# Will this change to a Trainium2 kernel pass its check?

The kernel runs 3 model parts in a row (loftr, citri, dsdec) on the 8 cores of one Trainium2 chip. It is written with Tile and Bass and kept as a source tree under src/, which a build step joins into one file. The check builds it, runs it in the instruction-level simulator with the race detector on, and compares the outputs with a reference. The source before the change passes.

## The change

~~~diff
--- a/src/citri/out.py
+++ b/src/citri/out.py
@@ -16,8 +16,8 @@
     return n._replace(pe=n.pe + 1, act=n.act + 1)
 def places(k, every):
     return [[(every[96 + 116 * r:212 + 116 * r, :], k.a.y1r[0:116, :]), (every[12 * r:12 * r + 12, :], k.a.y1r[116:128, :])] for r in range(8)]
-def send(k, every, far, sent):
-    exchange.to_rank0(k, places(k, every), (), far, sent)
+def send(k, every, far, sent, ready):
+    exchange.to_rank0(k, places(k, every), ready, far, sent)
 def keep(k, every, own):
     for dst, src in places(k, every)[0]:
         k.nc.sync.dma_start(out=dst, in_=src).then_inc(own, 16)
--- a/src/common/arena.py
+++ b/src/common/arena.py
@@ -14,7 +14,7 @@
     ("ident", [128, 128], BF), ("ones5", [128, 128], BF), ("ones10", [128, 128], BF), ("ones11", [128, 128], BF),
     ("e0", [128, 182], BF), ("edge", [128, 4], F32), ("eps", [128, 2], F32), ("brow", [128, 4, 512], BF),
     ("vr1", [8, 128], BF), ("vr1b", [20, 128], BF), ("vc1", [128, 28], F32), ("vr2", [88, 128], BF), ("vr2b", [57, 128], BF), ("vc2", [128, 145], F32),
-    ("vr3", [32, 128], BF), ("vc3", [128, 32], F32), ("turn", [64, 64], BF), ("dbgt", [2, 72], BF), ("gc", [6, 512], BF), ("cs", [64, 2], F32), ("csb", [64, 2], BF),
+    ("vr3", [32, 128], BF), ("vc3", [128, 32], F32), ("turn", [64, 64], BF), ("gc", [6, 512], BF), ("cs", [64, 2], F32), ("csb", [64, 2], BF),
 ]
 ACT1 = [
     ("x", [128, 2, 512], BF), ("xh", [128, 2, 512], BF), ("st1", [128, 2, 6], F32), ("mv1", [128, 2, 2], F32), ("rs1", [128, 2], F32),
--- a/src/common/exchange.py
+++ b/src/common/exchange.py
@@ -65,18 +65,4 @@
     order = mybir.DependencyInfo(mybir.DependencyClass.Sync, mybir.DependencyReason.DATA)
     k.tc.add_manual_dep(store.ins, send.ins.name, order, reason="behind the send")
     k.tc.no_sync_barrier()
-def debug(k, dbg, loc):
-    pool = k.nc.gpsimd
-    for arm in pool.switch_core_id(n=CHIP_ARMS):
-        rank = arm.logical % 8
-        if rank:
-            pool.remote_sem_update(remote_sem=dbg[rank], local_sem=loc, **target(arm, 0))
-            pool.wait_ge(loc, engines(arm))
-            for j in range(1, 8):
-                pool.nop().then_inc(dbg[j], engines(BY_CORE[j]))
-def debug_wait(k, dbg, engine, e):
-    for j in range(1, 8):
-        engine.wait_ge(dbg[j], engines(BY_CORE[j]))
-        c = 4 * j + 32 * e
-        engine.dma_start(out=k.a.dbgt[:, c:c + 4], in_=k.a.dbgt[:, 64:68]).then_inc(k.small[4], 16)
 
--- a/src/common/kernel.py
+++ b/src/common/kernel.py
@@ -19,7 +19,7 @@
         self.own = [tc.alloc_semaphore(f"own{i}") for i in range(2)]
         self.y0 = tc.nc.dram_tensor("y0_every", [1280, 512], BF)
         self.y1 = tc.nc.dram_tensor("y1_every", [1024, 1024], BF)
-        self.mark = [tc.alloc_semaphore(f"mark{i}") for i in range(14)]
+        self.mark = [tc.alloc_semaphore(f"mark{i}") for i in range(15)]
 def close(k, n, fin):
     nc = k.nc
     for engine, sem, count in ((nc.tensor, k.pe, n.pe), (nc.scalar, k.act, n.act), (nc.vector, k.dve, n.dve), (nc.gpsimd, k.pool, n.pool)):
--- a/src/loftr/out.py
+++ b/src/loftr/out.py
@@ -16,8 +16,8 @@
 def places(k, every):
     return [[(every[96 + 116 * r:212 + 116 * r, :], k.a.y0r[0:116, 0, :]), (every[12 * r:12 * r + 12, :], k.a.y0r[116:128, 0, :]),
                (every[1024 + 32 * r:1056 + 32 * r, :], k.a.y0r[0:32, 1, :])] for r in range(8)]
-def send(k, every, far, sent):
-    exchange.to_rank0(k, places(k, every), (), far, sent)
+def send(k, every, far, sent, ready):
+    exchange.to_rank0(k, places(k, every), ready, far, sent)
 def keep(k, every, own):
     for dst, src in places(k, every)[0]:
         k.nc.sync.dma_start(out=dst, in_=src).then_inc(own, 16)
--- a/src/schedule.py
+++ b/src/schedule.py
@@ -15,7 +15,7 @@
     return k.tc.tile_critical(name=f"section{i}", done=done)
 def first(k):
     with section(k, 0, "01234567", "ident ones5 ones10 ones11 e0 eps edge x vr1 vr1b brow vc1 xh st1 mv1 rs1 hT neg ek kk vv qT sn sd wk wv wq wo "
-                 "vr2 vr2b vc2 gl vr3 gc csb dbgt", (0, 4, k.a.ssend[:])):
+                 "vr2 vr2b vc2 gl vr3 gc csb", (0, 4, k.a.ssend[:])):
         load.start(k)
         n = consts.fixed(k, START)
         k.nc.tensor.wait_ge(k.dve, 1)
@@ -35,20 +35,13 @@
         n = consts.means(k, n)
         n = state.blank(k, n)
         consts.warm(k, 3, 24)
-        k.nc.vector.memset(k.a.dbgt[:], 0.0).then_inc(k.dve, 1)
-        n = n._replace(dve=n.dve + 1)
-        k.dbg = [[k.tc.alloc_semaphore(f"dbg{e}_{j}", fresh=True) for j in range(8)] for e in range(2)]
-        k.loc = [k.tc.alloc_semaphore(f"dloc{e}") for e in range(2)]
-        k.nc.gpsimd.wait_ge(k.mark[0], 4)
-        exchange.debug(k, k.dbg[0], k.loc[0])
         close(k, n, k.fin[0])
     return n
 def second(k, n):
     a = k.a
     with section(k, 1, "01234567", "ident e0 ones5 ones10 eps edge sall sn sd qT neg mixT x brow wo x1b mu1 c1 c1q rs2 h2 gb1 vc1 vc2 diag wmup hid1 wmdown wup "
-                 "wdown wsq wex y0c y0o vr3 vc3 csb cs turn ub mu2 c2 c2q rs3 gb2 hid2 wq3 wkv wuk lat0 lat1 lat2 lat3 lat4 lat5 rot qs qpad latz PT dbgt",
-                 (11, 1, a.h3[:])):
-        exchange.debug_wait(k, k.dbg[0], k.nc.sync, 0)
+                 "wdown wsq wex y0c y0o vr3 vc3 csb cs turn ub mu2 c2 c2q rs3 gb2 hid2 wq3 wkv wuk lat0 lat1 lat2 lat3 lat4 lat5 rot qs qpad latz PT",
+                 (11, 1, a.h3[:]), (10, 1, a.y0r[:])):
         stream.behind(k, 1)
         n = load3.columns(k, n)
         n = mlp.bias(k, n)
@@ -72,26 +65,29 @@
         k.nc.vector.wait_ge(k.dve, n.dve)
         k.nc.vector.nop().then_inc(k.mark[11], 1)
         n = ffn.up(k, n, True)
+        n = out.copy(k, n, r.pe)
+        k.nc.vector.wait_ge(k.dve, n.dve)
+        k.nc.vector.nop().then_inc(k.mark[10], 1)
         stream.run(k, load3.WQ, load3.second(k))
         close(k, n, k.fin[1])
     k.tc.no_sync_barrier()
-    return n, r
-def half(k, n, r):
+    return n
+def half(k, n):
     a = k.a
     ffn.pair(k)
-    with section(k, 7, "01234567", "y0r gb2 h3p hidp psend wup wdown"):
+    with k.tc.tile_critical(name="rows0", done={(k.mark[9], 1): [k.y0[:, :], a.y0r[:]]}):
+        out.send(k, k.y0, k.far[0], k.sent[0], ())
+        k.nc.gpsimd.nop().then_inc(k.mark[9], 1)
+    k.tc.no_sync_barrier()
+    with section(k, 7, "01234567", "gb2 h3p hidp psend wup wdown"):
         n = ffn.up(k, n, False)
-        n = out.copy(k, n, r.pe)
         n = ffn.partial(k, n)
         close(k, n, k.fin[7])
     k.tc.no_sync_barrier()
     ffn.parts(k, n)
-    with section(k, 8, "01234567", "ident ones5 y0o vc2 hid2 precv wdown yT ysum ysb wsq wuk wukT lat0 lat1 lat2 latT dbgt", (1, 3, a.e2s[:])):
+    with section(k, 8, "01234567", "ident ones5 y0o vc2 hid2 precv wdown yT ysum ysb wsq wuk wukT lat0 lat1 lat2 latT", (1, 3, a.e2s[:])):
         n = ffn.down(k, n)
         n = gate.squeeze(k, n, k.mark[1])
-        k.nc.gpsimd.wait_ge(k.mark[1], 3)
-        exchange.debug(k, k.dbg[1], k.loc[1])
-        exchange.debug_wait(k, k.dbg[1], k.nc.sync, 1)
         n = cache.keys(k, n)
         n = cache.latents(k, n, 0, ((3, 5, 7), (4, 6, 1)), ((k.act, n.act), (k.dve, n.dve)))
         consts.warm(k, 0, 20)
@@ -149,18 +145,15 @@
     n = first(k)
     state.gather(k)
     stream.release(k)
-    n, r = second(k, n)
-    n = half(k, n, r)
+    n = second(k, n)
+    n = half(k, n)
     gate.gather(k)
     stream.release(k)
-    with k.tc.tile_critical(name="rows", done={(k.mark[10], 1): [k.y0[:, :], k.a.y0r[:]]}):
-        out.send(k, k.y0, k.far[0], k.sent[0])
-        k.nc.gpsimd.nop().then_inc(k.mark[10], 1)
     n = third(k, n)
     query3.scatter(k)
     stream.release(k)
-    with k.tc.tile_critical(name="rows", done={(k.mark[13], 1): [k.y1[:, :], k.a.y1r[:]]}):
-        out2.send(k, k.y1, k.far[1], k.sent[1])
+    with k.tc.tile_critical(name="rows1", done={(k.mark[13], 1): [k.y1[:, :], k.a.y1r[:]]}):
+        out2.send(k, k.y1, k.far[1], k.sent[1], ((k.dve, n.dve + 1),))
         k.nc.gpsimd.nop().then_inc(k.mark[13], 1)
     n = fourth(k, n)
     with k.tc.tile_critical(name="landed", done={(k.mark[8], 1): [k.y0[:, :], k.a.y0r[:]]}):
@@ -168,10 +161,10 @@
         exchange.landed(k, k.y0, k.far[0], 3, (k.own[0], 48), k.mark[8])
     sent = ffn3.gather_mix(k)
     exchange.store(k, k.y0, k.outs[0], sent)
-    with section(k, 4, "4", "wo3 mixall y1r", (5, 1, k.a.os[:]), (9, 1, k.y1[:, :])):
+    with section(k, 4, "4", "wo3 mixall y1r", (5, 1, k.a.os[:]), (14, 1, k.y1[:, :])):
         n = ffn3.oproj(k, n, k.mark[5])
         out2.keep(k, k.y1, k.own[1])
-        exchange.landed(k, k.y1, k.far[1], 2, (k.own[1], 32), k.mark[9])
+        exchange.landed(k, k.y1, k.far[1], 2, (k.own[1], 32), k.mark[14])
         close(k, n, k.fin[4])
     ffn3.gather_o(k)
     stream.release(k)
@@ -186,7 +179,6 @@
     with section(k, 6, "014", "hidall wdown3 fall fs xn y2T y2r ident"):
         n = d = ffn3.down(k, n)
         final.send(k, d)
-        k.nc.gpsimd.wait_ge(k.small[4], 240)
         k.nc.gpsimd.wait_ge(k.sent[3], 48)
         n = final.total(k, n)
         close(k, n, k.fin[6])
~~~

## Review

Nothing has been printed yet beyond the change itself, which moves the y0 send earlier, adds a ready argument and drops the debug semaphores. What order of sections and marks does src/schedule.py set through section 1 before the change?

~~~text
$ cat -n src/schedule.py | sed -n '1,80p'
1	from src.citri import conv, ffn, gate
2	from src.citri import load as load2
3	from src.citri import norm as norm2
4	from src.citri import out as out2
5	from src.common import consts, exchange, softmax, stream
6	from src.common.kernel import CLOSERS, START, close
7	from src.dsdec import attend, cache, final, latent
8	from src.dsdec import ffn as ffn3
9	from src.dsdec import load as load3
10	from src.dsdec import query as query3
11	from src.dsdec.config import SCALE
12	from src.loftr import kv, load, mlp, norm, oproj, out, query, state
13	def section(k, i, banks, names, *ready, rows=None):
14	    done = {(k.fin[i], CLOSERS): k.a.pick(names, banks) + ([rows[:, :]] if rows else [])} | {(k.mark[m], value): [tensor] for m, value, tensor in ready}
15	    return k.tc.tile_critical(name=f"section{i}", done=done)
16	def first(k):
17	    with section(k, 0, "01234567", "ident ones5 ones10 ones11 e0 eps edge x vr1 vr1b brow vc1 xh st1 mv1 rs1 hT neg ek kk vv qT sn sd wk wv wq wo "
18	                 "vr2 vr2b vc2 gl vr3 gc csb dbgt", (0, 4, k.a.ssend[:])):
19	        load.start(k)
20	        n = consts.fixed(k, START)
21	        k.nc.tensor.wait_ge(k.dve, 1)
22	        consts.warm(k, 3, 60)
23	        n = h = norm.first(k, n)
24	        n = p = kv.project(k, n, 0, h)
25	        n = h = norm.second(k, n)
26	        n = kv.counts(k, n)
27	        n = kv.activate(k, n, 0, p.pe)
28	        n = p = kv.project(k, n, 1, h)
29	        n = kv.activate(k, n, 1, p.pe)
30	        n = kv.state(k, n, k.mark[0])
31	        n = query.project(k, n)
32	        n = load2.taps(k, n)
33	        n = load2.columns(k, n)
34	        n = load.columns(k, n)
35	        n = consts.means(k, n)
36	        n = state.blank(k, n)
37	        consts.warm(k, 3, 24)
38	        k.nc.vector.memset(k.a.dbgt[:], 0.0).then_inc(k.dve, 1)
39	        n = n._replace(dve=n.dve + 1)
40	        k.dbg = [[k.tc.alloc_semaphore(f"dbg{e}_{j}", fresh=True) for j in range(8)] for e in range(2)]
41	        k.loc = [k.tc.alloc_semaphore(f"dloc{e}") for e in range(2)]
42	        k.nc.gpsimd.wait_ge(k.mark[0], 4)
43	        exchange.debug(k, k.dbg[0], k.loc[0])
44	        close(k, n, k.fin[0])
45	    return n
46	def second(k, n):
47	    a = k.a
48	    with section(k, 1, "01234567", "ident e0 ones5 ones10 eps edge sall sn sd qT neg mixT x brow wo x1b mu1 c1 c1q rs2 h2 gb1 vc1 vc2 diag wmup hid1 wmdown wup "
49	                 "wdown wsq wex y0c y0o vr3 vc3 csb cs turn ub mu2 c2 c2q rs3 gb2 hid2 wq3 wkv wuk lat0 lat1 lat2 lat3 lat4 lat5 rot qs qpad latz PT dbgt",
50	                 (11, 1, a.h3[:])):
51	        exchange.debug_wait(k, k.dbg[0], k.nc.sync, 0)
52	        stream.behind(k, 1)
53	        n = load3.columns(k, n)
54	        n = mlp.bias(k, n)
55	        n = norm2.bias(k, n)
56	        n = conv.diagonals(k, n, range(8))
57	        n = state.total(k, n)
58	        n = query.mix(k, n)
59	        n = o = oproj.run(k, n)
60	        n = mlp.norm(k, n)
61	        n = mlp.up(k, n)
62	        n = load3.turn(k, n)
63	        n = mlp.down(k, n)
64	        stream.run(k, load.WMUP, load.weights(k, "w_mup", "w_mdown"))
65	        stream.run(k, load2.WUP, load2.second(k, o.pe))
66	        n = conv.edges(k, n)
67	        load3.latent(k)
68	        n = c = conv.run(k, n)
69	        n = r = out.turn(k, n)
70	        n = load3.blank(k, n)
71	        n = norm2.run(k, n, c.pe)
72	        k.nc.vector.wait_ge(k.dve, n.dve)
73	        k.nc.vector.nop().then_inc(k.mark[11], 1)
74	        n = ffn.up(k, n, True)
75	        stream.run(k, load3.WQ, load3.second(k))
76	        close(k, n, k.fin[1])
77	    k.tc.no_sync_barrier()
78	    return n, r
79	def half(k, n, r):
80	    a = k.a
~~~

Those lines gave the order through section 1: out.turn at line 69 precedes norm2.run and ffn.up, and mark 11 is raised at line 73. What follows from half on, in particular in section 3, which stands behind the y1 send?

~~~text
$ cat -n src/schedule.py | sed -n '79,158p'
79	def half(k, n, r):
80	    a = k.a
81	    ffn.pair(k)
82	    with section(k, 7, "01234567", "y0r gb2 h3p hidp psend wup wdown"):
83	        n = ffn.up(k, n, False)
84	        n = out.copy(k, n, r.pe)
85	        n = ffn.partial(k, n)
86	        close(k, n, k.fin[7])
87	    k.tc.no_sync_barrier()
88	    ffn.parts(k, n)
89	    with section(k, 8, "01234567", "ident ones5 y0o vc2 hid2 precv wdown yT ysum ysb wsq wuk wukT lat0 lat1 lat2 latT dbgt", (1, 3, a.e2s[:])):
90	        n = ffn.down(k, n)
91	        n = gate.squeeze(k, n, k.mark[1])
92	        k.nc.gpsimd.wait_ge(k.mark[1], 3)
93	        exchange.debug(k, k.dbg[1], k.loc[1])
94	        exchange.debug_wait(k, k.dbg[1], k.nc.sync, 1)
95	        n = cache.keys(k, n)
96	        n = cache.latents(k, n, 0, ((3, 5, 7), (4, 6, 1)), ((k.act, n.act), (k.dve, n.dve)))
97	        consts.warm(k, 0, 20)
98	        close(k, n, k.fin[8])
99	    return n
100	def third(k, n):
101	    a = k.a
102	    with section(k, 2, "01234567", "ident ones5 eps e2r sq sqb vc2 gl wex x3f x3 yT y0o y1T y1r x3q xg vc3 r3 r3c ones10 wq3 wkv qn qr turn wukT rot latT rotT "
103	                 "wgate wupg lat3 lat4 lat5", (2, 1, a.kvs[:]), (3, 2, a.qs[:])):
104	        stream.behind(k, 2)
105	        stream.run(k, load3.WGATE, load3.third(k))
106	        n = gate.excite(k, n)
107	        consts.warm(k, 0, 16)
108	        n = gate.forward(k, n)
109	        n = query3.norm(k, n)
110	        n = load3.pads(k, n)
111	        n = q = query3.project(k, n, k.mark[2])
112	        n = query3.absorb(k, n, k.mark[3])
113	        n = o = out2.own(k, n)
114	        n = cache.latents(k, n, 3, ((2, 3, 4), (5, 6, 0)), ((k.act, q.act), (k.dve, q.dve), (k.mark[2], 1), (k.mark[3], 2)))
115	        n = cache.rotary(k, n, (7, 3, 5))
116	        n = out2.turn(k, n, o.dve)
117	        close(k, n, k.fin[2])
118	    return n
119	def fourth(k, n):
120	    with section(k, 3, "01234567", "ident eps qall qpad kvall latn lsq gc krt turn latT rotT latz P smx PT lat0 lat1 lat2 lat3 lat4 lat5 ctxT wuv0 wuv1 wuv2 wuv3 wo3 wupg fall", (4, 1, k.a.mixs[:])):
121	        stream.behind(k, 3)
122	        stream.run(k, load3.WUV, load3.fourth(k))
123	        n = p = attend.pack(k, n)
124	        n = final.blank(k, n)
125	        k.nc.tensor.wait_ge(k.act, p.act)
126	        k.nc.tensor.wait_ge(k.dve, p.dve)
127	        n = a = attend.scores(k, n, 0, 1)
128	        n = b = attend.scores(k, n, 1, 1)
129	        n = latent.run(k, n, k.small[10])
130	        k.nc.tensor.wait_ge(k.dve, n.dve)
131	        n = c = attend.scores(k, n, 0, 0)
132	        n = d = attend.scores(k, n, 1, 0)
133	        shifted = []
134	        for t, counts in enumerate(((a.pe, c.pe), (b.pe, d.pe))):
135	            n = softmax.shift(k, n, attend.spans(k, t), k.a.smx[:, t, :], SCALE, counts)
136	            shifted.append(n.dve)
137	        scaled = []
138	        for t in range(2):
139	            n = w = attend.weights(k, n, t, shifted[t])
140	            n = softmax.divide(k, n, k.a.P[:, t, :], k.a.smx[:, t, :], w.act)
141	            scaled.append(n.dve)
142	        for t in range(2):
143	            n = attend.turn(k, n, t, scaled[t])
144	        n = attend.context(k, n, k.small[10])
145	        n = attend.mix(k, n, k.mark[4])
146	        close(k, n, k.fin[3])
147	    return n
148	def run(k):
149	    n = first(k)
150	    state.gather(k)
151	    stream.release(k)
152	    n, r = second(k, n)
153	    n = half(k, n, r)
154	    gate.gather(k)
155	    stream.release(k)
156	    with k.tc.tile_critical(name="rows", done={(k.mark[10], 1): [k.y0[:, :], k.a.y0r[:]]}):
157	        out.send(k, k.y0, k.far[0], k.sent[0])
158	        k.nc.gpsimd.nop().then_inc(k.mark[10], 1)
~~~

Nothing printed so far shows how exchange.to_rank0 uses its third argument, ready, or on which queue its sends run. What do the functions of src/common/exchange.py do with ready, far, sent and own?

~~~text
$ cat -n src/common/exchange.py | sed -n '1,80p'
1	from concourse import mybir
2	from concourse.libnrt import ArmIdentity
3	from concourse.replica_groups import get_dma_mask_from_physical
4	CHIP_ARMS = 128
5	EVERY = [list(range(8))]
6	def broadcast(tc, *moves):
7	    with tc.collective(replica_groups=EVERY, shared_outs=[dst for dst, _, _ in moves], sems=len(moves)) as cc:
8	        incs = [cc.remote_dma_broadcast_einops(dst, src, remote_sem=recv, **pattern) for (dst, src, pattern), recv in zip(moves, cc.sems)]
9	        for (dst, _, _), recv, inc in zip(moves, cc.sems, incs):
10	            cc.wait_inc(recv, inc, acquire=[dst])
11	        return cc.last_trigger
12	GATHER = dict(repeat="R p f -> S p R f")
13	ARMS = 128
14	EVERY = [list(range(8))]
15	def broadcast(tc, *moves):
16	    with tc.collective(replica_groups=EVERY, shared_outs=[dst for dst, _, _ in moves], sems=len(moves)) as cc:
17	        incs = [cc.remote_dma_broadcast_einops(dst, src, remote_sem=recv, **pattern) for (dst, src, pattern), recv in zip(moves, cc.sems)]
18	        for (dst, _, _), recv, inc in zip(moves, cc.sems, incs):
19	            cc.wait_inc(recv, inc, acquire=[dst])
20	        return cc.last_trigger
21	GATHER = dict(repeat="R p f -> S p R f")
22	def target(arm, rank, arms):
23	    pa = arms[arm.logical - arm.logical % 8 + rank]
24	    return dict(pid=pa.pnc, routing_id=pa.rid, dma_engine_mask=get_dma_mask_from_physical(arm.pa.phys, pa.phys))
25	ARMS = [ArmIdentity(k, n=CHIP_ARMS) for k in range(CHIP_ARMS)]
26	BY_CORE = {arm.logical: arm for arm in ARMS}
27	def target(arm, rank):
28	    pa = BY_CORE[arm.logical - arm.logical % 8 + rank].pa
29	    return dict(pid=pa.pnc, routing_id=pa.rid, dma_engine_mask=get_dma_mask_from_physical(arm.pa.phys, pa.phys))
30	def engines(arm, rank=0):
31	    return bin(target(arm, rank)["dma_engine_mask"]).count("1")
32	def arrivals(count):
33	    (total,) = {sum(engines(BY_CORE[c + r]) for r in range(1, 8)) for c in range(0, CHIP_ARMS, 8)}
34	    return total * count
35	def to_rank0(k, places, ready, far, sent, ends=()):
36	    pool = k.nc.gpsimd
37	    for arm in pool.switch_core_id(n=CHIP_ARMS):
38	        rank = arm.logical % 8
39	        if rank:
40	            for sem, value in ready:
41	                pool.wait_ge(sem, value)
42	            for dst, src in places[rank]:
43	                pool.remote_dma(dst, src, remote_sem=far, local_sem=sent, **target(arm, 0))
44	            pool.nop().then_inc(far, arrivals(len(places[rank])))
45	            for sem, count in ends:
46	                pool.wait_ge(sem, engines(arm) * count)
47	def to_partner(k, credit, ready, count, dst, src, there):
48	    pool = k.nc.gpsimd
49	    for arm in pool.switch_core_id(n=CHIP_ARMS):
50	        other = target(arm, arm.logical % 8 ^ 1)
51	        assert engines(arm, arm.logical % 8 ^ 1) == 16
52	        if credit:
53	            pool.remote_sem_update(remote_sem=credit, local_sem=k.sent[3], **other)
54	            pool.wait_ge(credit, 16)
55	        pool.wait_ge(ready, count)
56	        pool.remote_dma(dst, src, remote_sem=there, local_sem=k.sent[3], **other)
57	def landed(k, every, far, count, own, mark):
58	    sp = k.nc.sync
59	    sp.clobber_nop([sp.lower_ap(every[:, :])])
60	    for sem, value in ((far, arrivals(count)), own):
61	        sp.wait_ge(sem, value)
62	    sp.nop().then_inc(mark, 1)
63	def store(k, every, out, send):
64	    store = k.nc.sync.dma_start(out=out[:, :], in_=every[:, :], cond=k.nc.sync.partition_id() == 0, max_dma_last_dim=512)
65	    order = mybir.DependencyInfo(mybir.DependencyClass.Sync, mybir.DependencyReason.DATA)
66	    k.tc.add_manual_dep(store.ins, send.ins.name, order, reason="behind the send")
67	    k.tc.no_sync_barrier()
68	def debug(k, dbg, loc):
69	    pool = k.nc.gpsimd
70	    for arm in pool.switch_core_id(n=CHIP_ARMS):
71	        rank = arm.logical % 8
72	        if rank:
73	            pool.remote_sem_update(remote_sem=dbg[rank], local_sem=loc, **target(arm, 0))
74	            pool.wait_ge(loc, engines(arm))
75	            for j in range(1, 8):
76	                pool.nop().then_inc(dbg[j], engines(BY_CORE[j]))
77	def debug_wait(k, dbg, engine, e):
78	    for j in range(1, 8):
79	        engine.wait_ge(dbg[j], engines(BY_CORE[j]))
80	        c = 4 * j + 32 * e
~~~

The exchange file showed that each of ranks 1 to 7 waits for every pair in ready before its remote_dma. The new y1 send waits for k.dve to reach n.dve plus 1, and the y0 send passes an empty ready. The change edits src/loftr/out.py, where y0r is written and sent. Which engine writes y0r in out.copy, and which counts does it return?

~~~text
$ cat -n src/loftr/out.py | sed -n '1,40p'
1	from src.common import exchange
2	from src.common.ops import AF
3	def turn(k, n):
4	    nc, a = k.nc, k.a
5	    nc.tensor.wait_ge(k.pool, n.pool)
6	    for t, m in ((0, 128), (1, 32)):
7	        for b in range(4):
8	            ins = nc.tensor.transpose(a.bf(4 + t)[:m, b * 128:b * 128 + 128], a.y0o[:, b, t * 128:t * 128 + m], a.ident[:])
9	        ins.then_inc(k.pe, 1)
10	    return n._replace(pe=n.pe + 2)
11	def copy(k, n, pe):
12	    for t, m in ((0, 128), (1, 32)):
13	        k.nc.vector.wait_ge(k.pe, pe - 1 + t)
14	        k.nc.vector.tensor_copy(k.a.y0r[:m, t, :], k.a.bf(4 + t)[:m, 0:512]).then_inc(k.dve, 1)
15	    return n._replace(dve=n.dve + 2)
16	def places(k, every):
17	    return [[(every[96 + 116 * r:212 + 116 * r, :], k.a.y0r[0:116, 0, :]), (every[12 * r:12 * r + 12, :], k.a.y0r[116:128, 0, :]),
18	               (every[1024 + 32 * r:1056 + 32 * r, :], k.a.y0r[0:32, 1, :])] for r in range(8)]
19	def send(k, every, far, sent):
20	    exchange.to_rank0(k, places(k, every), (), far, sent)
21	def keep(k, every, own):
22	    for dst, src in places(k, every)[0]:
23	        k.nc.sync.dma_start(out=dst, in_=src).then_inc(own, 16)
~~~

The change also edits src/citri/out.py for y1r. Which engine writes y1r in out2.turn, and with which count does it end, given the new wait of n.dve plus 1?

~~~text
$ cat -n src/citri/out.py | sed -n '1,40p'
1	from src.common import exchange
2	from src.common.ops import OP
3	def own(k, n):
4	    nc, a = k.nc, k.a
5	    for b in range(8):
6	        nc.vector.scalar_tensor_tensor(a.y1T[:, b, :], a.yT[:, b, :], a.gl[:, 2, b:b + 1], a.y0o[:, b % 4, 0:128], OP.mult, OP.add).then_inc(k.dve, 1)
7	    return n._replace(dve=n.dve + 8)
8	def turn(k, n, dve):
9	    nc, a = k.nc, k.a
10	    for b in range(8):
11	        nc.tensor.wait_ge(k.dve, dve - 7 + b)
12	        ins = nc.tensor.transpose(a.bf(1)[:, b * 128:b * 128 + 128], a.y1T[:, b, :], a.ident[:])
13	    ins.then_inc(k.pe, 1)
14	    nc.scalar.wait_ge(k.pe, n.pe + 1)
15	    nc.scalar.copy(a.y1r[:], a.bf(1)).then_inc(k.act, 1)
16	    return n._replace(pe=n.pe + 1, act=n.act + 1)
17	def places(k, every):
18	    return [[(every[96 + 116 * r:212 + 116 * r, :], k.a.y1r[0:116, :]), (every[12 * r:12 * r + 12, :], k.a.y1r[116:128, :])] for r in range(8)]
19	def send(k, every, far, sent):
20	    exchange.to_rank0(k, places(k, every), (), far, sent)
21	def keep(k, every, own):
22	    for dst, src in places(k, every)[0]:
23	        k.nc.sync.dma_start(out=dst, in_=src).then_inc(own, 16)
~~~

src/citri/out.py lines 14 to 16 showed y1r written by the scalar engine with k.act, while the new wait is on k.dve. The hazard is a blocked gpsimd queue at that wait; src/schedule.py lines 123 and 124 showed attend.pack and final.blank in section 3, right behind stream.behind and stream.run. Which engine makes the first k.dve increment of section 3, and what does it wait for?

~~~text
$ cat -n src/dsdec/attend.py | sed -n '1,60p'
1	from src.common import softmax, stream
2	from src.dsdec.config import NEW, PAST, SCALE, SPANS
3	from src.dsdec.load import WUV
4	BANKS = ((4, 5), (6, 7))
5	def pack(k, n):
6	    for h, (copy, sem) in enumerate(((k.nc.vector.tensor_copy, k.dve), (k.nc.scalar.copy, k.act))):
7	        src = k.a.qall[:].rearrange("p r (c h) b -> p h c b r", h=2)[:, h]
8	        copy(k.a.qpad[:].rearrange("p c b (r h) -> p h c b r", h=2)[:, h, :, :, 0:8], src).then_inc(sem, 1)
9	    return n._replace(act=n.act + 1, dve=n.dve + 1)
10	def spans(k, t):
11	    return [k.a.f32(BANKS[t][s])[0:96, 0:SPANS[s][1]] for s in (1, 0)]
12	def scores(k, n, t, s):
13	    nc, a = k.nc, k.a
14	    at, m = SPANS[s]
15	    for c in range(5):
16	        for i in range(3):
17	            b, p = 3 * t + i, 128 if c < 4 else 64
18	            keys = a.latT[:, b, c, at:at + m] if c < 4 else a.rotT[:, b, at:at + m]
19	            ins = nc.tensor.matmul(a.f32(BANKS[t][s])[32 * i:32 * i + 32, 0:m], a.qpad[0:p, c, b, :], keys, start=c == 0, stop=c == 4)
20	    ins.then_inc(k.pe, 1)
21	    return n._replace(pe=n.pe + 1)
22	def weights(k, n, t, dve):
23	    return softmax.powers(k, n, spans(k, t), [k.a.P[:, t, at:at + m] for at, m in SPANS[::-1]], k.a.smx[:, t, :], SCALE, dve)
24	def turn(k, n, t, dve):
25	    nc, a = k.nc, k.a
26	    bank = a.bf(2 + t)
27	    nc.tensor.wait_ge(k.dve, dve)
28	    for j, at in enumerate(PAST):
29	        nc.tensor.transpose(bank[:, j * 96:j * 96 + 96], a.P[:, t, at:at + 128], a.ident[0:96, 0:96])
30	    nc.tensor.transpose(bank[0:1, 384:480], a.P[:, t, NEW:NEW + 1], a.ident[0:96, 0:96]).then_inc(k.pe, 1)
31	    engine, copy, sem = ((nc.scalar, nc.scalar.copy, k.act), (nc.vector, nc.vector.tensor_copy, k.dve))[t]
32	    engine.wait_ge(k.pe, n.pe + 1)
33	    copy(a.PT[:, t, 0:4, :].rearrange("p j c -> p (j c)"), bank[:, 0:384]).then_inc(sem, 1)
34	    copy(a.PT[0:1, t, 4, :], bank[0:1, 384:480]).then_inc(sem, 1)
35	    return n._replace(pe=n.pe + 1, **({"dve": n.dve + 2} if t else {"act": n.act + 2}))
36	def context(k, n, new):
37	    nc, a = k.nc, k.a
38	    nc.tensor.wait_ge(new, 16)
39	    for t in range(2):
40	        nc.tensor.wait_ge(k.dve if t else k.act, n.dve if t else n.act)
41	        for c in range(4):
42	            for i in range(3):
43	                b, cols = 3 * t + i, slice(c * 128, c * 128 + 128)
44	                out = a.f32(c // 2)[:, (c % 2) * 96 + b * 16:(c % 2) * 96 + b * 16 + 16]
45	                for j in range(5):
46	                    rows = a.lat[b][:, j, cols] if j < 4 else a.latz[:, b, cols]
47	                    ins = nc.tensor.matmul(out, rows, a.PT[:, t, j, 32 * i:32 * i + 16], start=j == 0, stop=j == 4)
48	            if t and c % 2:
49	                ins.then_inc(k.pe, 1)
50	    for h, (engine, copy, sem) in enumerate(((nc.scalar, nc.scalar.copy, k.act), (nc.vector, nc.vector.tensor_copy, k.dve))):
51	        engine.wait_ge(k.pe, n.pe + h + 1)
52	        copy(a.ctxT[:, 2 * h:2 * h + 2, :].rearrange("p c n -> p (c n)"), a.f32(h)[:, 0:192]).then_inc(sem, 1)
53	    return n._replace(pe=n.pe + 2, act=n.act + 1, dve=n.dve + 1)
54	def mix(k, n, mark):
55	    nc, a = k.nc, k.a
56	    for b in range(4):
57	        stream.wait(nc.tensor, k, WUV + b)
58	    nc.tensor.wait_ge(k.act, n.act)
59	    nc.tensor.wait_ge(k.dve, n.dve)
60	    for h in range(16):
~~~

src/dsdec/attend.py lines 6 to 8 make a copy from qall the first vector step of section 3, without any explicit wait. The stream functions release and behind surround the sends and have not been printed. On which engine do release, behind and run issue waits and DMAs?

~~~text
$ cat -n src/common/stream.py | sed -n '1,60p'
1	from src.common.kernel import RING
2	def run(k, first, loads):
3	    sp = k.nc.sync
4	    for i, (out, src, credits) in enumerate(loads, first):
5	        if i >= RING:
6	            sp.wait_ge(k.ring[i % RING], 16 * (i // RING))
7	        for sem, value in credits:
8	            sp.wait_ge(sem, value)
9	        sp.dma_start(out=out, in_=src).then_inc(k.ring[i % RING], 16)
10	def wait(engine, k, i):
11	    engine.wait_ge(k.ring[i % RING], 16 * (i // RING + 1))
12	def release(k):
13	    k.tc.no_sync_barrier()
14	    k.nc.gpsimd.nop().then_inc(k.go, 1)
15	    k.tc.no_sync_barrier()
16	def behind(k, i):
17	    k.nc.sync.wait_ge(k.go, i)
~~~

stream.release puts its gpsimd nop before the y1 send. Section 3 needs qall and kvall, which query3.scatter appears to fill before the y1 send. How does src/dsdec/query.py build that scatter?

~~~text
$ cat -n src/dsdec/query.py | sed -n '1,75p'
1	from src.common import exchange, stream
2	from src.common.ops import AF, OP, spread
3	from src.dsdec.config import VEC
4	from src.dsdec.load import WQ
5	def norm(k, n):
6	    nc, a = k.nc, k.a
7	    nc.scalar.wait_ge(k.dve, n.dve)
8	    nc.scalar.activation(out=a.x3q[:], in_=a.x3[:], func=AF.Square).then_inc(k.act, 1)
9	    nc.vector.wait_ge(k.dve, n.dve)
10	    for i in range(2):
11	        g = a.vc3[:, VEC["g_a"] + 8 * i:VEC["g_a"] + 8 * i + 8]
12	        nc.vector.tensor_tensor(a.xg[:, 8 * i:8 * i + 8, :], a.x3[:], spread(g, 2, 48), OP.mult).then_inc(k.dve, 1)
13	    nc.tensor.wait_ge(k.act, n.act + 1)
14	    for b in range(8):
15	        ins = nc.tensor.matmul(a.f32(2)[:, 0:48], a.ones10[:], a.x3q[:, b, :], start=b == 0, stop=b == 7)
16	    ins.then_inc(k.pe, 1)
17	    for b in range(8):
18	        ins = nc.tensor.matmul(a.f32(3)[0:48, 0:1], a.x3q[:, b, :], a.ones10[:, 0:1], start=b == 0, stop=b == 7)
19	    ins.then_inc(k.pe, 1)
20	    for i, (out, src, m) in enumerate(((a.r3[:], a.f32(2)[:, 0:48], 128), (a.r3c[:], a.f32(3)[0:48, 0:1], 48))):
21	        nc.scalar.wait_ge(k.pe, n.pe + i + 1)
22	        nc.scalar.activation(out=out, in_=src, func=AF.Ln, bias=a.eps[:m, 1:2]).then_inc(k.act, 1)
23	        nc.scalar.wait_ge(k.act, n.act + 2 * i + 2)
24	        nc.scalar.activation(out=out, in_=out, func=AF.Exp, scale=-0.5).then_inc(k.act, 1)
25	    return n._replace(pe=n.pe + 2, act=n.act + 5, dve=n.dve + 2)
26	def project(k, n, mark):
27	    nc, a = k.nc, k.a
28	    q, r, kv = a.f32(4)[:, 0:96], a.f32(5)[0:64, 0:96], a.f32(6)[0:48, 0:72]
29	    stream.wait(nc.tensor, k, WQ)
30	    for out, at, m in ((q, 0, 128), (r, 128, 64)):
31	        for h in range(2):
32	            for i in range(16):
33	                if i % 8 == 0:
34	                    nc.tensor.wait_ge(k.dve, n.dve - 1 + i // 8)
35	                ins = nc.tensor.matmul(out[:, h * 48:h * 48 + 48], a.wq3[:, i, h * 192 + at:h * 192 + at + m], a.xg[:, i, :], start=i == 0, stop=i == 15)
36	        ins.then_inc(k.pe, 1)
37	    nc.tensor.wait_ge(k.small[12], 16)
38	    for i in range(16):
39	        ins = nc.tensor.matmul(kv, a.xg[:, i, :], a.wkv[:, i, :], start=i == 0, stop=i == 15)
40	    ins.then_inc(k.pe, 1)
41	    nc.vector.wait_ge(k.act, n.act - 2)
42	    for i, (out, src, m) in enumerate(((a.qn, q, 128), (a.qr, r, 64))):
43	        nc.vector.wait_ge(k.pe, n.pe + i + 1)
44	        nc.vector.tensor_tensor(out[:], src.rearrange("p (h t) -> p h t", h=2), spread(a.r3[0:m, :], 1, 2), OP.mult).then_inc(k.dve, 1)
45	    nc.scalar.wait_ge(k.act, n.act)
46	    nc.scalar.wait_ge(k.pe, n.pe + 3)
47	    nc.scalar.activation(out=a.kvs[:], in_=kv, func=AF.Copy, scale=a.r3c[:, 0:1]).then_inc(mark, 1)
48	    return n._replace(pe=n.pe + 3, dve=n.dve + 2)
49	def absorb(k, n, mark):
50	    nc, a = k.nc, k.a
51	    nc.tensor.wait_ge(k.dve, n.dve - 1)
52	    for c in range(4):
53	        for h in range(2):
54	            at = (2 * c + h) * 48
55	            ins = nc.tensor.matmul(a.f32(7)[:, at:at + 48], a.wukT[:, h, c * 128:c * 128 + 128], a.qn[:, h, :], start=True, stop=True)
56	    ins.then_inc(k.pe, 1)
57	    nc.tensor.wait_ge(k.dve, n.dve)
58	    nc.tensor.matmul(a.f32(0)[0:64, 0:96], a.turn[:], a.qr[:].rearrange("p h t -> p (h t)"), start=True, stop=True).then_inc(k.pe, 1)
59	    nc.scalar.wait_ge(k.pe, n.pe + 1)
60	    qs = a.qs[:].rearrange("p s i b -> p i s b")
61	    nc.scalar.copy(qs[:, 0:8], a.f32(7)[:, 0:384].rearrange("p (i s b) -> p i s b", i=8, s=8)).then_inc(mark, 1)
62	    nc.vector.wait_ge(k.pe, n.pe + 2)
63	    nc.vector.tensor_copy(qs[0:64, 8:10], a.f32(0)[0:64, 0:96].rearrange("p (i s b) -> p i s b", i=2, s=8)).then_inc(mark, 1)
64	    return n._replace(pe=n.pe + 2)
65	def scatter(k):
66	    exchange.broadcast(k.tc, (k.a.kvall[:], k.a.kvs[:], dict(rearrange="R (S b) c -> S b R c")),
67	                       (k.a.qall[:].rearrange("p r i b -> p r (i b)"), k.a.qs[:].rearrange("p s i b -> p (s i b)"), dict(rearrange="R p (S f) -> S p R f")))
~~~

The queue hazard now turns on how Tile enters a tile_critical. The pages in docs may state how tile_critical bodies are entered, lowered and simulated by the scheduler. Which pages speak of tile_critical?

~~~text
$ grep -rnE tile_critical docs
(library or docs, not printed)
~~~

The docs grep pointed to docs/trainium-docs/programming-models/02-tile.md line 118 on. Which engines wait at the entry of a section with done, and for what?

~~~text
$ cat -n docs/trainium-docs/programming-models/02-tile.md | sed -n '114,175p'
(library or docs, not printed)
~~~

The page 02-tile.md, lines 118 to 175, showed that done removes the entry wait and exit drain, save in the cases of lines 159 and 160, that Tile adds the count at entry to a body's own wait_ge on a listed semaphore, which k.dve is not, and that in a section with done a remote DMA waits for what came earlier on any tensor the body uses. Whether the first vector step of section 3 needs only what stands ahead of the y1 send on gpsimd is still open for the arrival wait of qall. Line 171 of the page points to TileCollectiveContext in concourse/tile.py. What does that file say on wait_inc?

~~~text
$ grep -rnE 'REBASE|rebase|def wait_inc|acquire=' lib/concourse/tile.py
(library or docs, not printed)
~~~

The grep pointed to wait_inc at lines 727 to 800 of lib/concourse/tile.py, which the qall arrival uses. On which engine does that wait stand?

~~~text
$ cat -n lib/concourse/tile.py | sed -n '727,806p'
(library or docs, not printed)
~~~

The wait_inc lines say that a marker on a semaphore that is not kept, without block_collective, executes nothing itself; later accesses to qall, named in acquire, wait for the arrivals. The weight falls on the gpsimd queue, where the scatter, the release nop and the y1 send stand in that source order. Does the check agree that the changed kernel passes?

## Verdict

1. The change sends y0 before section 7, moves out.copy into section 1, renumbers marks, removes the debug exchange and dbgt, and makes the y1 send wait for k.dve at n.dve plus 1.
2. y0r: fin 7 covered it before. Now vector waits for k.dve, then raises mark 10; done lists y0r there, and Tile adds the wait ahead of the per-core arms (02-tile.md 153 to 156).
3. Marks: section 1 raises 10, rows0 raises 9, section 4 raises 14, within range(15).
4. Weightiest risk: gpsimd blocks at the y1 send. The first vector step of section 3 (attend.py 6 to 8) needs qall and qpad. The scatter and the release nop stand ahead, kept by no_sync_barrier (stream.py 13 to 15), and the qall marker executes nothing itself. Thus no cycle appears; y1r itself has Tile's wait on fin 2.

Forecast: passes.

## The check

~~~text
tile_stack_loftr_citri_dsdec.py: 34 modules, 1498 lines
Relative error of output 0 in the simulator: 2.718e-03
Relative error of output 1 in the simulator: 3.220e-03
Relative error of output 2 in the simulator: 4.538e-03
1 passed
~~~

## What the pass rests on

The check passed, so gpsimd was not held at that wait for good, though the pass does not say why. The early y0 send rests on mark 10, raised behind a wait for k.dve. Which lines in docs say whether a later nop on an engine may signal before the writes of the instruction ahead of it are finished?

~~~text
$ grep -rnE '[Nn]op.*(increment|signal|before|finish)|in flight.*same engine|same engine.*(overlap|in flight|pipelin)|pipelin.*same engine' docs
(library or docs, not printed)
~~~

The docs grep showed that docs/trainium-docs/memories/02-psum.md lines 212 to 214 say that a nop can signal once earlier engine instructions are dispatched, not finished, unless strict ordering is forced. The vector wait ahead of mark 10 is thus what makes the mark true. Does the kernel fail when that wait alone is taken away?

In section 1, vector waits for k.dve at n.dve between out.copy and the nop that raises mark 10. By those lines the nop alone can signal before the copies finish, unless strict ordering is forced, so that wait makes mark 10 mean that both copies into y0r have finished. The gpsimd remote_dma of rows0 reads y0r on the strength of mark 10, and nothing explicit in to_rank0 waits, since ready is empty. Without the wait the mark can rise while the second copy still writes, so the race detector should report a data race on y0r between that tensor_copy and the send.

~~~diff
--- a/src/schedule.py
+++ b/src/schedule.py
@@ -66,7 +66,6 @@
         k.nc.vector.nop().then_inc(k.mark[11], 1)
         n = ffn.up(k, n, True)
         n = out.copy(k, n, r.pe)
-        k.nc.vector.wait_ge(k.dve, n.dve)
         k.nc.vector.nop().then_inc(k.mark[10], 1)
         stream.run(k, load3.WQ, load3.second(k))
         close(k, n, k.fin[1])
~~~

A data race, reported by the race detector under its own name, is likely on y0r between the vector tensor_copy of src/loftr/out.py line 14 and the gpsimd remote_dma of rows0. The build should pass.

~~~text
tile_stack_loftr_citri_dsdec.py: 34 modules, 1497 lines
E   concourse.bass_interp.WorkerRaceCondition: Worker process crashed during simulation: 3 (exit code 1), 8 (exit code 1)
E   Worker 3 raised bass_rust.RaceCondition: Single-core race (core 2)
E   READ(timed_kernel/y0r_165) without proper synchronization with prior op WRITE(timed_kernel/y0r_165) which is DVE instruction #82, but this READ is only synchronized with DVE instructions through #77. The current op is SDMA packets on hostgen queue block 1 (after this core's REBASE #1) engines 0,1,2,3,4,5,6,7,8,9,10,11,12,13,14,15 (#4 on engine 0).
E   Prior Instruction I-1252 : DVE TensorCopy wait:S[at_pe]>=38 out=[dt.bfloat16@timed_kernel/y0r_165_set:[[1024, 128], [1, 512]]] in=[dt.bfloat16@bank4_set:[[1024, 128], [1, 512]]]  update:S[at_dve]++1 layer=timed_kernel
E   Current Instruction I-1963 :  PL RemoteDMAHostgenTriggerAnt out=[dt.bfloat16@y0_every_set+167936:[[1, 1], [1, 59392]]] in=[dt.bfloat16@timed_kernel/y0r_165_set:[[1024, 116], [1, 512]]] local_sem_update=SyncUpdate(sync_type='semaphore', id=140, ant_name='sent0', update_mode='sem-add-imm', update_value=16, update_reg=None) dma_engine_masks=[65535] alu_ops=[0] n_srcs=[1] n_dsts=[1] dst_core_ids=[4] dst_routing_ids=[0] dst_write_sems=[137] dst_write_sem_names=['far0'] src_core_ids=[256] src_read_sems=[256] src_read_sem_names=['']  layer=timed_kernel
E   Prior WRITE AP: PhysicalAccessPattern(ap=[[1024, 128], [1, 512]], offset=0, dtype=dt.bfloat16, dynamic_ap_info=None, memref='timed_kernel/y0r_165', memsetref='timed_kernel/y0r_165_set', shape_register=None, bass_ap=None)
E   Current READ AP: PhysicalAccessPattern(ap=[[1024, 116], [1, 512]], offset=0, dtype=dt.bfloat16, dynamic_ap_info=None, memref='timed_kernel/y0r_165', memsetref='timed_kernel/y0r_165_set', shape_register=None, bass_ap=None)
E   Shadow view of prior WRITE:833
E   Shadow view of current READ:837
E   Prior Instruction Traceback:
E     File "test_sim_stack_loftr_citri_dsdec.py", line 1161, in test_tile_stack_loftr_citri_dsdec
E       _rtest()
E     File "test_sim_stack_loftr_citri_dsdec.py", line 867, in test_tile_stack_loftr_citri_dsdec
E       _ret = tile_stack_loftr_citri_dsdec_kernel(tc, ins, outs)
E     File "src/main.py:9, in tile_stack_loftr_citri_dsdec_kernel
E       schedule__run(common_kernel__Kernel(tc, ins, outs))
E     File "src/schedule.py:147, in schedule__run
E       n = schedule__second(k, n)
E     File "src/schedule.py:68, in schedule__second
E       n = loftr_out__copy(k, n, r.pe)
E     File "src/loftr/out.py:14, in loftr_out__copy
E       k.nc.vector.tensor_copy(k.a.y0r[:m, t, :], k.a.bf(4 + t)[:m, 0:512]).then_inc(k.dve, 1)
E   Current Instruction Traceback:
E     File "test_sim_stack_loftr_citri_dsdec.py", line 1161, in test_tile_stack_loftr_citri_dsdec
E       _rtest()
E     File "test_sim_stack_loftr_citri_dsdec.py", line 867, in test_tile_stack_loftr_citri_dsdec
E       _ret = tile_stack_loftr_citri_dsdec_kernel(tc, ins, outs)
E     File "src/main.py:9, in tile_stack_loftr_citri_dsdec_kernel
E       schedule__run(common_kernel__Kernel(tc, ins, outs))
E     File "src/schedule.py:148, in schedule__run
E       n = schedule__half(k, n)
E     File "src/schedule.py:78, in schedule__half
E       loftr_out__send(k, k.y0, k.far[0], k.sent[0], ())
E     File "src/loftr/out.py:20, in loftr_out__send
E       common_exchange__to_rank0(k, loftr_out__places(k, every), ready, far, sent)
E     File "src/common/exchange.py:43, in common_exchange__to_rank0
E       pool.remote_dma(dst, src, remote_sem=far, local_sem=sent, **common_exchange__target(arm, 0))
E   caused by RuntimeError: in instruction I-1963: OpDebugInfo(OpDebugInfoData { op_name: None, tensorizer_id: None, filename: Some("tile_stack_loftr_citri_dsdec.py"), lineno: Some(331), bass_funcname: Some("common_exchange__to_rank0"), kernel_name: Some("test_tile_stack_loftr_citri_dsdec:timed_kernel"), 
E   (The other workers' errors are in this exception's `raised`, and on stderr.)
1 failed
~~~

## Why

In src/schedule.py, section 1 now copies banks 4 and 5 into y0r; vector waits for k.dve at n.dve before its nop raises mark 10, listed for y0r. The rows0 send passes an empty ready. By docs/trainium-docs/memories/02-psum.md, unless strict ordering is forced, a nop's increment can fire once earlier instructions are dispatched but not complete. With that wait alone removed, the check ended in RaceCondition: the rows0 remote DMA's read of y0r was synchronized with DVE only through #77, while the TensorCopy from bank4 was #82. With it, the check passed. The runs do not isolate the y1 send's k.dve wait, the renumbered marks or the removed debug exchange. In these runs, the y0 send held where vector waited for k.dve past out.copy before its nop incremented the semaphore listed for y0r, and failed without that wait.

Read before the verdict: src/schedule.py:1-80, src/schedule.py:79-158, src/common/exchange.py:1-80, src/loftr/out.py:1-40, src/citri/out.py:1-40, src/dsdec/attend.py:1-60, src/common/stream.py:1-60, src/dsdec/query.py:1-75, docs/trainium-docs/programming-models/02-tile.md:114-175, lib/concourse/tile.py:727-806.
